# Will this change to a Trainium2 kernel pass its check?

The kernel runs 3 model parts in a row (wan, longf, mobilellm) on the 8 cores of one Trainium2 chip. It is written with Tile and Bass and kept as a source tree under src/, which a build step joins into one file. The check builds it, runs it in the instruction-level simulator with the race detector on, and compares the outputs with a reference. The source before the change passes.

## The change

~~~diff
--- a/src/schedule.py
+++ b/src/schedule.py
@@ -10,7 +10,7 @@
 from src.longf import weights as l_weights
 from src.mobilellm import attend as m_attend, down as m_down, enter as m_enter, output as m_output, plan as m_plan
 from src.mobilellm import up as m_up, weights as m_weights
-from src.wan import attention as w_attention, bias as w_bias, cross, cross_output, down, memkv, mod, norm, output, plan as w_plan, qkv, up
+from src.wan import attention as w_attention, bias as w_bias, cross, cross_output, down, memkv, mod, norm, plan as w_plan, qkv, up
 from src.wan import weights as w_weights
 from src.wan.tokens import own, rows_of
 FIRST, LAST = w_plan.STAGES[0], m_plan.STAGES[-1]
@@ -48,7 +48,6 @@
     mod.spread(kit)
     with section(kit, "cross gain") as s:
         w_bias.load_gain(kit, s)
-    output.run(kit)
     cross.run(kit)
     cross_output.run(kit)
     with section(kit, "longf loads") as s:
--- a/src/wan/cross.py
+++ b/src/wan/cross.py
@@ -1,8 +1,8 @@
 from src.common.base import ACT, ALU, AX
 from src.common.lines import section
 from src.common.warm import warm
-from src.wan.query import project
-from src.wan.wide import blocks
+from src.wan import config as C, output, query
+from src.wan.wide import Wide, blocks
 class Cross:
     def __init__(self, kit, s):
         self.kit, self.s, self.topped = kit, s, []
@@ -80,9 +80,10 @@
         self.s.finish(dve, sb[f"cmix{g}"])
 def run(kit):
     sb = kit.sb
-    with section(kit, "wan cross query and attention") as s:
-        x = Cross(kit, s)
-        project(kit, s, x)
+    with section(kit, "wan output and cross-attention") as s:
+        x, w = Cross(kit, s), query.sums(kit, s)
+        query.project(kit, s, x, w, output.run(kit, s, w))
+        co = sums(kit, s)
         warm(kit, s, 2, 14)
         x.exp(0, x.topped[0])
         ready = x.diagonals(0)
@@ -92,15 +93,29 @@
         x.exp(2, x.topped[2])
         ready = x.diagonals(1)
         x.values(0)
-        warm(kit, s, 7, 3)
         x.turn(1, ready)
+        s.pe.after(s.dve, x.mixed[0])
+        s.pe.after(s.act, x.exped[1])
+        for j in range(3):
+            co.step(0, j)
         ready = x.diagonals(2)
         x.values(1)
-        warm(kit, s, 7, 3)
+        s.pe.after(s.act, x.exped[2])
+        co.step(0, 3)
+        co.step(1, 0)
+        co.step(2, 0)
         x.turn(2, ready)
+        co.step(1, 1)
+        co.step(2, 1)
         x.values(2)
+        s.drop("w_co0", hold=True)
+        s.keep("w_co1")
         s.finish(s.dve, sb["stat"], sb["diag4"], sb["cq"])
         s.finish(s.act, sb["p2"], sb["p2_t"])
-        s.finish(s.pe, sb["memkv_all"], sb["p2"], sb["p2_t"], sb["heat"], *(sb[f"q2_t{c}"] for c in range(3)))
+        s.finish(s.pe, sb["memkv_all"], sb["p2"], sb["p2_t"], sb["heat"], *(sb[f"q2_t{c}"] for c in range(3)), *(sb[f"cmix{c}"] for c in range(3)), *kit.ps)
         s.finish(s.dve, sb["p2_t"], sb["ident"], *(sb[f"q2_t{c}"] for c in range(3)))
+BEGUN = (4, 2, 2)
+CO = (7, 0, 1)
+def sums(kit, s, opened=False):
+    return Wide(kit, s, "co", [(bank, 512 * c, 512) for c, bank in enumerate(CO)], list(range(C.KT)), lambda k: kit.sb[f"cmix{k // 4}"][:, k % 4, :], opened)
 
--- a/src/wan/cross_output.py
+++ b/src/wan/cross_output.py
@@ -3,23 +3,33 @@
 from src.common.lines import section
 from src.common.norms import moments, normalize, rsqrt, stats
 from src.common.warm import warm
-from src.wan import config as C
-from src.wan.wide import cut, wide
+from src.wan import config as C, cross
+from src.wan.wide import cut
 EMPTIER = ("act", "act", "act", "dve", "dve", "dve", "act", "dve", "act", "dve", "act", "dve")
+BANKS = (3, 4, 5, 2)
+def matmuls(kit, s):
+    w = cross.sums(kit, s, True)
+    for j in range(2, 6):
+        for c in range(3):
+            if j >= cross.BEGUN[c]:
+                w.step(c, j)
+    ends = [w.end(c, 6) for c in range(3)]
+    w.drop(True, 1)
+    return w, ends
 def run(kit):
     nc, sb = kit.nc, kit.sb
     with swap(kit, [(sb[f"h2_oth{c}"][:], sb[f"h2{c}"][:]) for c in range(3)]):
         with section(kit, "wan cross output") as s:
             pe, dve, act = s.pe, s.dve, s.act
-            s.claim(dve, sb["x2"], sb["x2_h"])
+            s.claim(dve, sb["x2"], sb["x2_h"], sb["stat"], *(sb[f"h2{c}"] for c in range(3)))
             s.claim(act, *(sb[f"h2{c}"] for c in range(3)))
-            ends = wide(kit, s, "co", list(range(C.KT)), lambda k: sb[f"cmix{k // 4}"][:, k % 4, :], hold=True, bias=False)
+            w, ends = matmuls(kit, s)
             warm(kit, s, 6, 8)
-            st, x2 = sb["stat"][:, 0:21], sb["x2"][:]
-            for c in range(3):
-                dve.after(pe, ends[c])
-                dve.did(nc.vector.tensor_tensor(out=sb["x2"][:, cut(c)], in0=kit.bank(c), in1=sb["x1"][:, cut(c)], op=ALU.add))
-                s.finish(dve, kit.ps[c // 2])
+            st, x2 = sb["stat"], sb["x2"][:]
+            for c, end in enumerate(ends):
+                dve.after(pe, end)
+                dve.did(nc.vector.tensor_tensor(out=sb["x2"][:, cut(c)], in0=w.psum(c), in1=sb["x1"][:, cut(c)], op=ALU.add))
+                s.touch(dve, cross.CO[c])
                 dve.after(dve)
                 stats(s, x2, st, c, 3)
             moments(s, st, 3)
@@ -27,14 +37,14 @@
             rsqrt(s, st[:, 20:21], st[:, 19:20], "eps6")
             dve.after(act)
             ready = [normalize(s, sb["x2_h"][:, cut(c)], sb["x2"][:, cut(c)], st[:, 18:19], st[:, 20:21]) for c in range(3)]
+            emptied = {}
             for k in range(C.KT):
                 if k % 4 == 0:
                     pe.after(dve, ready[k // 4])
-                p = kit.bank16((3 + k) % 8)[:, 0:128]
-                if k >= 8:
-                    pe.after(*emptied[k - 8])
-                else:
-                    emptied = {} if k == 0 else emptied
+                bank = BANKS[k % 4]
+                p = kit.bank16(bank)[:, 0:128]
+                if k >= 4:
+                    pe.after(*emptied[k - 4])
                 line = getattr(s, EMPTIER[k])
                 line.after(pe, pe.did(nc.tensor.transpose(p, sb["x2_h"][:, k * 128:(k + 1) * 128], sb["ident"][:])))
                 scale, shift, out = sb["mod"][:, 48 + k:49 + k], sb["mod"][:, 36 + k:37 + k], sb[f"h2{k // 4}"][:, k % 4, :]
@@ -43,8 +53,9 @@
                 else:
                     n = dve.did(nc.vector.tensor_scalar(out=out, in0=p, scalar1=scale, scalar2=shift, op0=ALU.mult, op1=ALU.add))
                 emptied[k] = (line, n)
-                s.finish(line, sb[f"h2{k // 4}"], kit.ps[(3 + k) % 8 // 2])
+                s.touch(line, bank)
+                s.finish(line, sb[f"h2{k // 4}"])
             s.finish(dve, sb["x2"], sb["x1"], sb["x2_h"], sb["stat"], sb["mod"])
             s.finish(act, sb["eps6"])
-            s.finish(pe, *(sb[f"cmix{c}"] for c in range(3)), sb["x2_h"], sb["ident"], sb["heat"])
+            s.finish(pe, *(sb[f"cmix{c}"] for c in range(3)), sb["x2_h"], sb["ident"], sb["heat"], *kit.ps)
 
--- a/src/wan/output.py
+++ b/src/wan/output.py
@@ -1,33 +1,53 @@
 from src.common.base import ACT, ALU
-from src.common.lines import section
-from src.wan.wide import blocks, cut, turn, wide
+from src.wan import config as C
+from src.wan.wide import Wide, blocks, cut, turn
 ORDER = [3 * g + h for h in range(3) for g in range(4)]
+PARTS = ((5, 0, 512), (6, 512, 512), (7, 1024, 256), (4, 1280, 256))
+TURNS = (3, 5, 6)
 def block(kit, k):
     return kit.sb[f"mix_all{k % 3}"][:, 2 * (k // 3):2 * (k // 3) + 2, :]
-def run(kit):
-    nc, sb = kit.nc, kit.sb
-    with section(kit, "wan output") as s:
-        pe, dve, act = s.pe, s.dve, s.act
-        s.claim(dve, sb["x1"], sb["x1_b"])
-        s.claim(act, *(sb[f"x1_t{c}"] for c in range(3)))
-        ends = wide(kit, s, "o", ORDER, lambda k: block(kit, k), True, 4)
-        s.refill(pe, ends[0])
-        for c in range(3):
-            dve.after(pe, ends[c])
-            dve.did(nc.vector.tensor_tensor(out=sb["x1"][:, cut(c)], in0=kit.bank(c), in1=sb["gate2"][:, cut(c)], op=ALU.mult))
-            s.finish(dve, kit.ps[c // 2])
-            dve.after(dve)
-            ready = dve.did(nc.vector.tensor_tensor(out=sb["x1_b"][:, cut(c)], in0=sb["x1"][:, cut(c)], in1=sb["x_own"][:, cut(c)], op=ALU.add))
-            pe.after(dve, ready)
-            p = kit.bank16(3 + c)
-            act.after(pe, turn(kit, s, c, sb["x1_b"], p))
-            act.did(nc.scalar.activation(sb[f"x1_t{c}"][:], blocks(p), ACT.Copy))
-            s.finish(act, kit.ps[(3 + c) // 2], sb[f"x1_t{c}"])
-        for c in range(3):
-            dve.did(nc.vector.tensor_tensor(out=sb["x1"][:, cut(c)], in0=sb["x1"][:, cut(c)], in1=sb["x_own"][:, cut(c)], op=ALU.add))
+def run(kit, s, queries):
+    nc, sb, (pe, dve, act) = kit.nc, kit.sb, (s.pe, s.dve, s.act)
+    s.claim(dve, sb["x1"], sb["x1_b"], sb["q2"], *(sb[f"q2_t{c}"] for c in range(3)))
+    s.claim(act, *(sb[f"x1_t{c}"] for c in range(3)), sb["cq"], sb["p2"], sb["p2_t"])
+    w = Wide(kit, s, "o", PARTS, ORDER, lambda k: block(kit, k))
+    w.bias()
+    w.all(0, 8)
+    ends = [w.end(i, 8) for i in range(len(PARTS))]
+    w.drop(hold=True)
+    s.refill(pe, ends[0])
+    ready = []
+    for i, end in enumerate(ends):
+        cols = w.columns(i)
+        dve.after(pe, end)
+        dve.did(nc.vector.tensor_tensor(out=sb["x1"][:, cols], in0=w.psum(i), in1=sb["gate2"][:, cols], op=ALU.mult))
+        s.touch(dve, PARTS[i][0])
         dve.after(dve)
-        for c in range(3):
-            dve.did(nc.vector.tensor_tensor(out=sb["x1"][:, cut(c)], in0=sb["x1"][:, cut(c)], in1=sb["b_co"][:, cut(c)], op=ALU.add))
-        s.finish(dve, sb["x1"], sb["x_own"], sb["gate2"], sb["b_co"])
-        s.finish(pe, *(sb[f"mix_all{h}"] for h in range(3)), sb["brow"], sb["ones_sq"], sb["x1_b"], sb["ident"])
+        ready.append(dve.did(nc.vector.tensor_tensor(out=sb["x1_b"][:, cols], in0=sb["x1"][:, cols], in1=sb["x_own"][:, cols], op=ALU.add)))
+    turned = {}
+    def turned_part(c, k, count, part, last):
+        p = kit.bank16(TURNS[c])
+        pe.after(dve, ready[part])
+        n = turn(kit, s, k, sb["x1_b"], p[:, 128 * (k % 4):], count)
+        if last:
+            act.after(pe, n)
+            turned[c] = act.did(nc.scalar.activation(sb[f"x1_t{c}"][:], blocks(p), ACT.Copy))
+            s.touch(act, TURNS[c])
+    turned_part(0, 0, 4, 0, True)
+    queries.bias()
+    turned_part(1, 4, 4, 1, True)
+    pe.after(act, turned[0])
+    queries.all(0, 2)
+    turned_part(2, 8, 2, 2, False)
+    turned_part(2, 10, 2, 3, True)
+    dve.after(dve)
+    for c in range(3):
+        dve.did(nc.vector.tensor_tensor(out=sb["x1"][:, cut(c)], in0=sb["x1"][:, cut(c)], in1=sb["x_own"][:, cut(c)], op=ALU.add))
+    dve.after(dve)
+    for c in range(3):
+        dve.did(nc.vector.tensor_tensor(out=sb["x1"][:, cut(c)], in0=sb["x1"][:, cut(c)], in1=sb["b_co"][:, cut(c)], op=ALU.add))
+    s.finish(dve, sb["x1"], sb["x_own"], sb["gate2"], sb["b_co"])
+    s.finish(pe, *(sb[f"mix_all{h}"] for h in range(3)), sb["x1_b"])
+    s.finish(act, *(sb[f"x1_t{c}"] for c in range(3)))
+    return turned
 
--- a/src/wan/plan.py
+++ b/src/wan/plan.py
@@ -1,10 +1,10 @@
 from src.common.base import BF, F32
 from src.wan.config import D, G, H, HALF, HEADS, HT, KT, TILES
-STAGES = ["w_mod", "w_ln", "w_qkv", "w_attn", "w_mix", "w_o", "w_cq", "w_cross", "w_co", "w_up", "w_down", "w_out"]
+STAGES = ["w_mod", "w_ln", "w_q", "w_qkv", "w_attn", "w_mix", "w_o", "w_cq", "w_cross", "w_co", "w_up", "w_down", "w_out"]
 BUFFERS = [
     ("cond_row", [1, 384], BF, "w_mod", "w_mod"), ("cond", [128, 3], BF, "w_mod", "w_attn"),
     ("vec_rows", [93, 128], BF, "w_mod", "w_mod"), ("vecs", [128, 93], F32, "w_mod", "w_up"),
-    ("mod_a", [128, 12], F32, "w_mod", "w_mod"), ("mod_a_row", [12, 1, 128], F32, "w_mod", "w_ln"), ("mod_a_rows", [96, 1, 128], F32, "w_mod", "w_ln"),
+    ("mod_a", [128, 12], F32, "w_mod", "w_mod"), ("mod_a_row", [12, 1, 128], F32, "w_mod", "w_q"), ("mod_a_rows", [96, 1, 128], F32, "w_mod", "w_q"),
     ("mod_b", [128, 24], F32, "w_qkv", "w_qkv"), ("mod_b_row", [12, 2, 128], F32, "w_qkv", "w_attn"), ("mod_b_rows", [96, 2, 128], F32, "w_qkv", "w_attn"),
     ("gate_rows", [12, 2, 128], BF, "w_qkv", "w_attn"),
     ("mod", [128, 72], F32, "w_mod", "w_co"),
@@ -14,14 +14,14 @@
     ("brow", [128, D], BF, "w_attn", "w_cq"), ("brow_g", [128, 768], BF, "w_mod", "w_qkv"),
     ("g_q", [128, G], BF, "w_mod", "w_qkv"), ("g_k", [128, G], BF, "w_mod", "w_qkv"), ("g_ck", [128, G], BF, "w_mod", "w_qkv"),
     ("g_cq", [128, D], BF, "w_attn", "w_cq"),
-    *((f"x_half{j}", [128, 2, D], BF, "w_mod", "w_ln") for j in range(2)), ("ln_stat", [128, 84], F32, "w_ln", "w_ln"), *((f"h_t{b}", [128, KT, 256], BF, "w_ln", "w_qkv") for b in range(2)),
-    ("cos", [128, TILES, 64], BF, "w_mod", "w_ln"), ("sin", [128, TILES, 64], BF, "w_mod", "w_ln"),
-    ("cos2", [128, TILES, 64, 2], BF, "w_ln", "w_qkv"), ("sin2", [128, TILES, 64, 2], BF, "w_ln", "w_qkv"),
-    ("raw", [128, 2, G], BF, "w_qkv", "w_qkv"), ("rope_a", [128, 2, G], BF, "w_qkv", "w_qkv"), ("rope_b", [128, 2, G], BF, "w_qkv", "w_qkv"),
-    ("rot", [128, 2, TILES, G], BF, "w_qkv", "w_qkv"), ("square", [128, 512], BF, "w_qkv", "w_cq"),
-    ("ssq", [128, 9], F32, "w_qkv", "w_qkv"), ("sum_row", [9, 128], F32, "w_qkv", "w_qkv"), ("sum_rows", [72, 128], F32, "w_qkv", "w_qkv"),
-    ("rstd", [128, 9], F32, "w_qkv", "w_qkv"), ("stat", [128, 64], F32, "w_cross", "w_co"),
-    ("diag8", [128, 8, 128], BF, "w_qkv", "w_qkv"), ("diag4", [128, 4, 128], BF, "w_cross", "w_cross"), ("diag_m", [128, 128], BF, "w_qkv", "w_qkv"),
+    *((f"x_half{j}", [128, 2, D], BF, "w_mod", "w_q") for j in range(2)), ("ln_stat", [128, 84], F32, "w_ln", "w_ln"), *((f"h_t{b}", [128, KT, 256], BF, "w_q", "w_qkv") for b in range(2)),
+    ("cos", [128, TILES, 64], BF, "w_mod", "w_q"), ("sin", [128, TILES, 64], BF, "w_mod", "w_q"),
+    ("cos2", [128, TILES, 64, 2], BF, "w_q", "w_qkv"), ("sin2", [128, TILES, 64, 2], BF, "w_q", "w_qkv"),
+    ("raw", [128, 2, G], BF, "w_q", "w_qkv"), ("rope_a", [128, 2, G], BF, "w_q", "w_qkv"), ("rope_b", [128, 2, G], BF, "w_q", "w_qkv"),
+    ("rot", [128, 2, TILES, G], BF, "w_q", "w_qkv"), ("square", [128, 512], BF, "w_q", "w_cq"),
+    ("ssq", [128, 9], F32, "w_q", "w_qkv"), ("sum_row", [9, 128], F32, "w_qkv", "w_qkv"), ("sum_rows", [72, 128], F32, "w_qkv", "w_qkv"),
+    ("rstd", [128, 9], F32, "w_qkv", "w_qkv"), ("stat", [128, 64], F32, "w_o", "w_co"),
+    ("diag8", [128, 8, 128], BF, "w_qkv", "w_qkv"), ("diag4", [128, 4, 128], BF, "w_o", "w_cross"), ("diag_m", [128, 128], BF, "w_qkv", "w_qkv"),
     *((f"k_{o}{h}", [128, 512], BF, "w_qkv", "w_attn") for h in range(HEADS) for o in ("own", "oth")),
     ("v_own", [128, TILES, G], BF, "w_qkv", "w_attn"), ("v_oth", [128, TILES, G], BF, "w_qkv", "w_attn"),
     *((f"q_t{h}", [128, 512], BF, "w_qkv", "w_attn") for h in range(HEADS)),
@@ -30,9 +30,9 @@
     *((f"mix{h}", [128, 8, 64], BF, "w_attn", "w_mix") for h in range(3)), *((f"mix_all{h}", [128, 8, 64], BF, "w_attn", "w_o") for h in range(3)),
     ("x_own", [128, D], BF, "w_attn", "w_o"), ("gate2", [128, D], BF, "w_attn", "w_o"), ("gate5", [128, D], BF, "w_attn", "l_o"),
     ("x1", [128, D], F32, "w_o", "w_up"), ("b_co", [128, D], BF, "w_attn", "w_o"), ("b_down", [128, D], BF, "w_up", "w_up"), ("x1_b", [128, D], BF, "w_o", "w_o"), *((f"x1_t{c}", [128, 4, 128], BF, "w_o", "w_cq") for c in range(3)),
-    ("q2", [128, D], BF, "w_cq", "w_cq"), *((f"q2_t{c}", [128, 4, 128], BF, "w_cq", "w_cross") for c in range(3)), ("cq", [128, 4], F32, "w_cq", "w_cross"),
-    ("p2", [128, H, 256], BF, "w_cross", "w_cross"), ("p2_t", [128, 2 * H, 128], BF, "w_cross", "w_cross"),
-    *((f"cmix{c}", [128, 4, 128], BF, "w_cross", "w_co") for c in range(3)), ("x2", [128, D], F32, "w_co", "l_o"),
+    ("q2", [128, D], BF, "w_o", "w_cq"), *((f"q2_t{c}", [128, 4, 128], BF, "w_o", "w_cross") for c in range(3)), ("cq", [128, 4], F32, "w_o", "w_cross"),
+    ("p2", [128, H, 256], BF, "w_o", "w_cross"), ("p2_t", [128, 2 * H, 128], BF, "w_o", "w_cross"),
+    *((f"cmix{c}", [128, 4, 128], BF, "w_o", "w_co") for c in range(3)), ("x2", [128, D], F32, "w_co", "l_o"),
     ("x2_h", [128, D], BF, "w_co", "w_co"), *((f"h2{o}{c}", [128, 4, 128], BF, "w_co", "w_up") for c in range(3) for o in ("", "_oth")),
     ("hid", [128, HT, 256], BF, "w_up", "l_o"), ("x2g", [128, 384], F32, "w_down", "l_o"),
     *((f"part{i}{o}", [128, HALF], BF, "w_down", "l_o") for i in range(2) for o in ("", "_oth")),
--- a/src/wan/query.py
+++ b/src/wan/query.py
@@ -1,39 +1,52 @@
 from src.common.base import ACT, ALU, AX
 from src.common.norms import rsqrt
 from src.wan import config as C
-from src.wan.wide import blocks, cut, turn, wide
-def project(kit, s, cross):
+from src.wan.wide import Wide, blocks, cut, turn
+TAIL = 6
+def sums(kit, s):
+    return Wide(kit, s, "cq", [(c, 512 * c, 512) for c in range(3)], list(range(C.KT)), lambda k: kit.sb[f"x1_t{k // 4}"][:, k % 4, :])
+def project(kit, s, cross, w, turned):
     nc, sb = kit.nc, kit.sb
     pe, dve, act = s.pe, s.dve, s.act
     total = sb["cq"][:, 3:4]
-    ends = wide(kit, s, "cq", list(range(C.KT)), lambda k: sb[f"x1_t{k // 4}"][:, k % 4, :])
-    ready, squared, turned = [], [], []
+    w.all(2, 4)
+    pe.after(act, turned[1])
+    w.all(4, C.KT - TAIL)
+    pe.after(act, turned[2])
+    ends = [w.end(c, C.KT - TAIL) for c in range(3)]
+    w.drop()
+    ready, squared, topped = [], [], []
     for c in range(3):
         dve.after(pe, ends[c])
         ready.append(dve.did(nc.vector.tensor_tensor(out=sb["q2"][:, cut(c)], in0=kit.bank(c), in1=sb["g_cq"][:, cut(c)], op=ALU.mult)))
         act.after(dve, ready[c])
         act.after(act)
         squared.append(act.did(nc.scalar.activation(sb["square"][:, 0:512], kit.bank(c), ACT.Square, accum_out=sb["cq"][:, c:c + 1])))
+    turns, scored = [], {}
     for c, bank in enumerate((3, 0, 1)):
         pe.after(dve, ready[c])
         if c:
             pe.after(act, squared[bank])
-        turned.append(turn(kit, s, c, sb["q2"], kit.bank16(bank)))
-    for c, bank in enumerate((3, 0, 1)):
-        dve.after(pe, turned[c])
+        turns.append(turn(kit, s, 4 * c, sb["q2"], kit.bank16(bank)))
+    def scores(c, bank):
+        dve.after(pe, turns[c])
         pe.after(dve, dve.did(nc.vector.tensor_copy(sb[f"q2_t{c}"][:], blocks(kit.bank16(bank)))))
         if c == 2:
             pe.after(act, squared[1])
-        turned.append(cross.scores(c))
-        if c == 1:
-            dve.after(act, squared[2])
-            act.after(dve, dve.did(nc.vector.tensor_reduce(out=total, in_=sb["cq"][:, 0:3], axis=AX.X, op=ALU.add)))
-            scaled = rsqrt(s, total, total, "eps6", 1.0 / C.D)
-    for c in range(3):
-        cross.top(c, turned[3 + c])
-        if c == 0:
-            dve.after(act, scaled)
-            dve.did(nc.vector.tensor_scalar(out=total, in0=total, scalar1=C.SCALE, scalar2=None, op0=ALU.mult))
+        scored[c] = cross.scores(c)
+    scores(0, 3)
+    scores(1, 0)
+    dve.after(act, squared[2])
+    act.after(dve, dve.did(nc.vector.tensor_reduce(out=total, in_=sb["cq"][:, 0:3], axis=AX.X, op=ALU.add)))
+    scaled = rsqrt(s, total, total, "eps6", 1.0 / C.D)
+    cross.top(0, scored[0])
+    dve.after(act, scaled)
+    dve.did(nc.vector.tensor_scalar(out=total, in0=total, scalar1=C.SCALE, scalar2=None, op0=ALU.mult))
+    dve.after(dve)
+    cross.topped.append(cross.scale(0))
+    scores(2, 1)
+    for c in range(1, 3):
+        cross.top(c, scored[c])
         dve.after(dve)
         cross.topped.append(cross.scale(c))
     s.finish(dve, sb["g_cq"])
--- a/src/wan/wide.py
+++ b/src/wan/wide.py
@@ -1,34 +1,35 @@
 from src.wan import config as C
 from src.wan.bias import bias_row
-def wide(kit, s, name, order, lhs, hold=False, tail=6, bias=True):
-    nc, views = kit.nc, {}
-    def weights(j):
-        if j // 2 not in views:
-            views[j // 2] = s.weights(f"w_{name}{j // 2}")
-        return views[j // 2]
-    def step(j, c):
-        w = weights(j)[:, j % 2, c * 512:(c + 1) * 512]
-        return nc.tensor.matmul(kit.bank(c), lhsT=lhs(order[j]), rhs=w, start=j == 0 and not bias, stop=j == C.KT - 1)
-    for c in range(3 * bias):
-        bias_row(kit, kit.bank(c), f"b_{name}", c * 512, 512)
-    for j in range(C.KT - tail):
-        for c in range(3):
-            last = step(j, c)
-        if j % 2:
-            s.pe.did(last)
-            s.drop(f"w_{name}{j // 2}", hold=hold)
-    ends = []
-    for c in range(3):
-        for j in range(C.KT - tail, C.KT):
-            last = step(j, c)
-        ends.append(s.pe.did(last))
-    for i in range((C.KT - tail) // 2, C.KT // 2):
-        s.drop(f"w_{name}{i}", hold=hold)
-    return ends
-def turn(kit, s, c, src, psum):
-    for j in range(4):
-        k = 4 * c + j
-        last = kit.nc.tensor.transpose(psum[:, j * 128:(j + 1) * 128], src[:, k * 128:(k + 1) * 128], kit.sb["ident"][:])
+class Wide:
+    def __init__(self, kit, s, name, parts, order, lhs, opened=False):
+        self.kit, self.s, self.name, self.parts, self.order, self.lhs, self.opened, self.views = kit, s, name, parts, order, lhs, opened, {}
+    def psum(self, i):
+        return self.kit.bank(self.parts[i][0])[:, 0:self.parts[i][2]]
+    def columns(self, i):
+        return slice(self.parts[i][1], self.parts[i][1] + self.parts[i][2])
+    def bias(self):
+        for i, (_, first, n) in enumerate(self.parts):
+            bias_row(self.kit, self.psum(i), f"b_{self.name}", first, n)
+        self.opened = True
+    def step(self, i, j):
+        if j // 2 not in self.views:
+            self.views[j // 2] = self.s.weights(f"w_{self.name}{j // 2}")
+        w = self.views[j // 2][:, j % 2, self.columns(i)]
+        return self.kit.nc.tensor.matmul(self.psum(i), lhsT=self.lhs(self.order[j]), rhs=w, start=j == 0 and not self.opened, stop=j == C.KT - 1)
+    def all(self, lo, hi):
+        for j in range(lo, hi):
+            for i in range(len(self.parts)):
+                self.step(i, j)
+    def end(self, i, first):
+        for j in range(first, C.KT):
+            last = self.step(i, j)
+        return self.s.pe.did(last)
+    def drop(self, hold=False, first=0):
+        for i in range(first, C.KT // 2):
+            self.s.drop(f"w_{self.name}{i}", hold=hold)
+def turn(kit, s, k, src, psum, count=4):
+    for j in range(count):
+        last = kit.nc.tensor.transpose(psum[:, j * 128:(j + 1) * 128], src[:, (k + j) * 128:(k + j + 1) * 128], kit.sb["ident"][:])
     return s.pe.did(last)
 def cut(c, n=512):
     return slice(c * n, (c + 1) * n)
~~~

## Review

The change merges the output stage, the query stage and cross-attention into one section and replaces wide by a class Wide. Which files does src hold, so that the section, claim, finish, touch, keep and drop code can be located?

~~~text
$ wc -l src/*
     1 src/NAME
   206 src/build.py
    58 src/common/arena.py
   162 src/common/attend.py
    30 src/common/base.py
    38 src/common/consts.py
    95 src/common/exchange.py
    85 src/common/lines.py
    17 src/common/norms.py
    55 src/common/stream.py
     3 src/common/warm.py
     7 src/landing.py
    38 src/longf/attend.py
     6 src/longf/config.py
   136 src/longf/down.py
    85 src/longf/enter.py
    28 src/longf/norm.py
    80 src/longf/output.py
    15 src/longf/plan.py
    70 src/longf/project.py
    21 src/longf/up.py
    15 src/longf/weights.py
     7 src/main.py
    50 src/mobilellm/attend.py
     4 src/mobilellm/config.py
    52 src/mobilellm/down.py
    41 src/mobilellm/enter.py
    39 src/mobilellm/hidden.py
    51 src/mobilellm/output.py
    24 src/mobilellm/plan.py
    91 src/mobilellm/project.py
    51 src/mobilellm/up.py
    30 src/mobilellm/weights.py
   105 src/schedule.py
    43 src/wan/attention.py
    24 src/wan/bias.py
    13 src/wan/config.py
   105 src/wan/cross.py
    49 src/wan/cross_output.py
    61 src/wan/down.py
    49 src/wan/memkv.py
   100 src/wan/mod.py
    97 src/wan/norm.py
    32 src/wan/output.py
    40 src/wan/plan.py
   146 src/wan/qkv.py
    41 src/wan/query.py
    20 src/wan/tokens.py
    51 src/wan/up.py
    27 src/wan/weights.py
    36 src/wan/wide.py
  2730 total
~~~

The listing showed src/common/lines.py with 85 lines and src/common/arena.py with 58, the likely homes of sections and memory placement. How do claim, finish, after, did, drop, refill and weights work in src/common/lines.py, and do touch and keep exist there?

~~~text
$ cat -n src/common/lines.py | sed -n '1,80p'
1	from contextlib import contextmanager
2	class Line:
3	    def __init__(self, engine, sem):
4	        self.engine, self.sem, self.n = engine, sem, 0
5	    def did(self, inst, by=1):
6	        inst.then_inc(self.sem, by)
7	        self.n += by
8	        return self.n
9	    def after(self, line, n=None):
10	        self.engine.wait_ge(line.sem, line.n if n is None else n)
11	class Section:
12	    def __init__(self, kit):
13	        nc, sem = kit.nc, kit.sems
14	        self.kit, self.done, self.loaded, self.read, self.groups, self.touched, self.recent = kit, {}, {}, {}, {}, {}, []
15	        self.pe, self.dve, self.act = Line(nc.tensor, sem["pe"]), Line(nc.vector, sem["dve"]), Line(nc.scalar, sem["act"])
16	        self.pool, self.sp = Line(nc.gpsimd, sem["pool"]), Line(nc.sync, sem["sp"])
17	    def finish(self, line, *tensors, n=None):
18	        self.done.setdefault((line.sem, line.n if n is None else n), []).extend(t[:] for t in tensors)
19	    def claim(self, line, *tensors):
20	        line.engine.clobber_nop([line.engine.lower_ap(t[:]) for t in tensors])
21	    def touch(self, line, *banks):
22	        for bank in banks:
23	            self.touched[line.sem, bank // 2] = line.n
24	    def load(self, group, tensor, parts, engine=None, reads=()):
25	        engine = engine or self.kit.nc.sync
26	        sem = self.kit.sems[group]
27	        entry = self.groups.setdefault(group, [sem, 0, []])
28	        for dst, src in parts:
29	            engine.dma_start(out=dst, in_=src).then_inc(sem, 16)
30	            entry[1] += 16
31	        entry[2] += [tensor, *reads]
32	    def weights(self, name, line=None):
33	        stream = self.kit.stream
34	        slot = stream.slot(name)
35	        if slot in self.loaded:
36	            (line or self.pe).engine.wait_ge(stream.sems[slot], self.loaded[slot])
37	        return stream.get(name)
38	    def drop(self, name, line=None, n=None, hold=False):
39	        stream, line = self.kit.stream, line or self.pe
40	        self.read[stream.slot(name)] = (line, line.n if n is None else n)
41	        stream.release(name)
42	        if not hold:
43	            self.refill()
44	    def release(self, name):
45	        self.kit.stream.release(name)
46	    def refill(self, line=None, n=None, upto=None, pace=None):
47	        stream = self.kit.stream
48	        if line:
49	            self.sp.after(line, n)
50	        while (slot := stream.free(upto)) is not None:
51	            if slot in self.read:
52	                self.sp.after(*self.read[slot])
53	            if pace and len(self.recent) >= pace:
54	                self.sp.engine.wait_ge(*self.recent[-pace])
55	            self.loaded[slot] = stream.issue(self.loaded.get(slot, 0))
56	            self.recent.append((stream.sems[slot], self.loaded[slot]))
57	    def prefetch(self, count):
58	        stream = self.kit.stream
59	        for _ in range(count):
60	            slot = stream.free(None)
61	            self.loaded[slot] = stream.issue()
62	    def keep(self, *names, line=None):
63	        stream, line = self.kit.stream, line or self.pe
64	        for name in names:
65	            self.read[stream.slot(name)] = (line, line.n)
66	    def close(self):
67	        stream = self.kit.stream
68	        for slot, (line, n) in self.read.items():
69	            if slot not in self.loaded:
70	                self.finish(line, stream.slots[slot], n=n)
71	        for (sem, pair), n in self.touched.items():
72	            self.done.setdefault((sem, n), []).append(self.kit.ps[pair][:])
73	        for line in (self.pe, self.dve, self.act, self.pool, self.sp):
74	            if line.n:
75	                self.done.setdefault((line.sem, line.n), [])
76	        for sem, n, tensors in self.groups.values():
77	            self.done.setdefault((sem, n), []).extend(t[:] for t in tensors)
78	        for slot, n in self.loaded.items():
79	            self.done.setdefault((stream.sems[slot], n), []).append(stream.slots[slot][:])
80	@contextmanager
~~~

The listing showed src/common/arena.py with 58 lines. How does it place the named buffers by stage, who may share bytes, and what are the units of kit.ps?

~~~text
$ cat -n src/common/arena.py | sed -n '1,58p'
1	from src.common.base import BF, F32, U8, nbytes
2	ARENA_BYTES = 206 * 1024
3	RING_SLOTS, SLOT_BYTES = 20, 6144
4	PAD = 64
5	FAR = 5
6	def round_up(n):
7	    return (n + PAD - 1) // PAD * PAD
8	def plan(rows, stages, base):
9	    for far in range(FAR, 0, -1):
10	        out = place(rows, stages, base, far)
11	        if not isinstance(out, str):
12	            return out
13	    raise AssertionError(out)
14	def place(rows, stages, base, far):
15	    at = {s: i for i, s in enumerate(stages)}
16	    size_of = lambda r: round_up(nbytes(r[1], r[2]))
17	    life = lambda r: at[r[4]] - at[r[3]] + 1
18	    todo = sorted(rows, key=lambda r: (life(r) < len(stages), -life(r) * size_of(r), r[0]))
19	    placed, out = [], {}
20	    for name, shape, dtype, first, last in todo:
21	        lo, hi, size = at[first], at[last], round_up(nbytes(shape, dtype))
22	        assert lo <= hi and name not in out, name
23	        best = None
24	        for offset in sorted({0, *(o + s for o, s, _, _ in placed), *(o - size for o, _, _, _ in placed)}):
25	            if offset < 0 or offset + size > base:
26	                continue
27	            gap = far
28	            for o, s, a, b in placed:
29	                if o < offset + size and offset < o + s:
30	                    gap = min(gap, a - hi if a > hi else lo - b)
31	            if gap > 0 and (best is None or gap > best[0]):
32	                best = (gap, offset)
33	        if not best:
34	            return f"{name}: no {size} bytes at {first}..{last}"
35	        placed.append((best[1], size, lo, hi))
36	        out[name] = (best[1], shape, dtype)
37	    return out
38	class Arena:
39	    def __init__(self, ctx, nc, rows, groups, stages):
40	        region = ctx.enter_context(nc.sbuf_tensor("arena", [128, ARENA_BYTES], U8))
41	        base = nc.lookup_mloc(region).addr
42	        self.ring = [
43	            nc.alloc_sbuf_tensor_at(f"ring{i}", [128, SLOT_BYTES // 2], BF, offset=base + i * SLOT_BYTES)
44	            for i in range(RING_SLOTS)
45	        ]
46	        at, self.of, named = RING_SLOTS * SLOT_BYTES, {}, {r[0]: r for r in rows}
47	        for group in groups:
48	            size = 0
49	            for name in group:
50	                _, shape, dtype, _, _ = named.pop(name)
51	                self.of[name] = nc.alloc_sbuf_tensor_at(name, list(shape), dtype, offset=base + at)
52	                size = max(size, round_up(nbytes(shape, dtype)))
53	            at += size
54	        for name, (offset, shape, dtype) in plan(list(named.values()), stages, ARENA_BYTES - at).items():
55	            self.of[name] = nc.alloc_sbuf_tensor_at(name, list(shape), dtype, offset=base + at + offset)
56	        self.ps = [ctx.enter_context(nc.psum_tensor(f"ps{i}", [128, 1024], F32)) for i in range(4)]
57	    def __getitem__(self, name):
58	        return self.of[name]
~~~

The listing showed src/common/stream.py with 55 lines, the likely home of streamed weights. How does it manage the slots and their semaphores?

~~~text
$ cat -n src/common/stream.py | sed -n '1,55p'
1	from src.common.arena import RING_SLOTS, SLOT_BYTES
2	PIECE, WHOLE = 512, None
3	LONG = 1537
4	class Load:
5	    def __init__(self, name, shape, parts, piece=PIECE):
6	        size = 2
7	        for d in shape:
8	            size *= d
9	        assert size <= SLOT_BYTES, (name, size)
10	        self.name, self.shape, self.parts, self.piece = name, shape, parts, piece
11	def pieces(dst, src, piece):
12	    n = dst.shape[-1]
13	    parts = -(-n // (piece or n))
14	    if parts == 1 or n % parts or n >= LONG:
15	        return [(dst, src)]
16	    size = n // parts
17	    at = (slice(None),) * (len(dst.shape) - 1)
18	    return [(dst[(*at, slice(i * size, (i + 1) * size))], src[(*at, slice(i * size, (i + 1) * size))]) for i in range(parts)]
19	def block(name, src, shape, piece=PIECE):
20	    return Load(name, shape, lambda view: [(view, src)], piece)
21	class Stream:
22	    def __init__(self, kit, loads):
23	        self.nc, self.slots, self.loads = kit.nc, kit.sb.ring, loads
24	        self.at = {load.name: i for i, load in enumerate(loads)}
25	        assert len(self.at) == len(loads)
26	        self.issued, self.released = 0, 0
27	        self.sems = [kit.tc.alloc_semaphore(f"slot{i}") for i in range(RING_SLOTS)]
28	    def view(self, i):
29	        load = self.loads[i]
30	        n = 1
31	        for d in load.shape:
32	            n *= d
33	        flat = self.slots[i % RING_SLOTS][:, 0:n]
34	        dims = " ".join(f"d{j}" for j in range(len(load.shape)))
35	        return flat.rearrange(f"p ({dims}) -> p {dims}", **{f"d{j}": d for j, d in enumerate(load.shape)})
36	    def issue(self, count=0):
37	        i = self.issued
38	        load = self.loads[i]
39	        for dst, src in (piece for pair in load.parts(self.view(i)) for piece in pieces(*pair, load.piece)):
40	            self.nc.sync.dma_start(out=dst, in_=src).then_inc(self.sems[i % RING_SLOTS], 16)
41	            count += 16
42	        self.issued += 1
43	        return count
44	    def slot(self, name):
45	        return self.at[name] % RING_SLOTS
46	    def free(self, upto):
47	        ready = self.issued < min(self.at[upto] if upto else len(self.loads), self.released + RING_SLOTS)
48	        return self.issued % RING_SLOTS if ready else None
49	    def release(self, name):
50	        assert self.at[name] == self.released, (name, self.loads[self.released].name)
51	        self.released += 1
52	    def get(self, name):
53	        i = self.at[name]
54	        assert self.released <= i < self.issued, (name, i, self.released, self.issued)
55	        return self.view(i)
~~~

The listing showed src/wan/cross.py with 105 lines. Which banks, tiles and waits does Cross use in scores, top, scale, exp, diagonals, turn and values?

~~~text
$ cat -n src/wan/cross.py | sed -n '1,80p'
1	from src.common.base import ACT, ALU, AX
2	from src.common.lines import section
3	from src.common.warm import warm
4	from src.wan.query import project
5	from src.wan.wide import blocks
6	class Cross:
7	    def __init__(self, kit, s):
8	        self.kit, self.s, self.topped = kit, s, []
9	        self.exped, self.emptied, self.mixed, self.turned = {}, {}, {}, {}
10	    def pair(self, g):
11	        return self.kit.pair((2, 3, 0)[g])
12	    def scores(self, g):
13	        pe, sb, p = self.s.pe, self.kit.sb, self.pair(g)
14	        for j in range(4):
15	            h = 4 * g + j
16	            keys = sb["memkv_all"][:, 2 * (h // 3):2 * (h // 3) + 2, h % 3, :]
17	            last = pe.engine.matmul(p[:, j * 256:(j + 1) * 256], lhsT=sb[f"q2_t{g}"][:, j, :], rhs=keys, start=True, stop=True)
18	        return pe.did(last)
19	    def top(self, g, scored):
20	        dve, st = self.s.dve, self.kit.sb["stat"]
21	        top = st[:, 4 * g:4 * g + 4]
22	        dve.after(self.s.pe, scored)
23	        dve.did(dve.engine.tensor_reduce(out=top, in_=self.pair(g).rearrange("p (a b) -> p a b", a=4), axis=AX.X, op=ALU.max, negate=True))
24	        self.s.touch(dve, (4, 6, 0)[g])
25	    def scale(self, g):
26	        top = self.kit.sb["stat"][:, 4 * g:4 * g + 4]
27	        return self.s.dve.did(self.s.dve.engine.tensor_scalar(out=top, in0=top, scalar1=self.kit.sb["cq"][:, 3:4], scalar2=None, op0=ALU.mult))
28	    def exp(self, g, topped):
29	        act, sb = self.s.act, self.kit.sb
30	        st, p = sb["stat"], self.pair(g)
31	        act.after(self.s.dve, topped)
32	        for j in range(4):
33	            h = 4 * g + j
34	            self.exped[g] = act.did(act.engine.activation(
35	                sb["p2"][:, h, :], p[:, j * 256:(j + 1) * 256], ACT.Exp, scale=sb["cq"][:, 3:4], bias=st[:, h:h + 1], accum_out=st[:, 12 + h:13 + h]))
36	        self.s.touch(act, (4, 6, 0)[g])
37	    def diagonals(self, g):
38	        dve, sb = self.s.dve, self.kit.sb
39	        inverse = sb["stat"][:, 24 + 4 * g:28 + 4 * g]
40	        dve.after(self.s.act, self.exped[g])
41	        dve.did(dve.engine.reciprocal(out=inverse, in_=sb["stat"][:, 12 + 4 * g:16 + 4 * g]))
42	        dve.after(dve)
43	        if g >= 1:
44	            dve.after(self.s.pe, self.turned[g - 1])
45	        for j in range(4):
46	            n = dve.did(dve.engine.tensor_scalar(out=sb["diag4"][:, j, :], in0=sb["ident"][:], scalar1=inverse[:, j:j + 1], scalar2=None, op0=ALU.mult))
47	        return n
48	    def turn(self, g, ready):
49	        pe, act, dve, sb = self.s.pe, self.s.act, self.s.dve, self.kit.sb
50	        pe.after(dve, ready)
51	        if g >= 1:
52	            pe.after(act, self.emptied[g - 1][0])
53	            pe.after(dve, self.emptied[g - 1][1])
54	        t, out = self.kit.pair(1), sb["p2_t"][:, 8 * g:8 * g + 8, :]
55	        for b in range(8):
56	            last = pe.engine.matmul(t[:, b * 128:(b + 1) * 128], lhsT=sb["p2"][:, 4 * g + b // 2, b % 2 * 128:b % 2 * 128 + 128], rhs=sb["diag4"][:, b // 2, :], start=True, stop=True)
57	            if b == 3:
58	                first = pe.did(last)
59	        self.turned[g] = pe.did(last)
60	        act.after(pe, first)
61	        a = act.did(act.engine.activation(out[:, 0:4, :], blocks(t[:, 0:512]), ACT.Copy))
62	        dve.after(pe, self.turned[g])
63	        self.s.touch(act, 2)
64	        self.emptied[g] = (a, dve.did(dve.engine.tensor_copy(out[:, 4:8, :], blocks(t[:, 512:1024]))))
65	        self.s.touch(dve, 2)
66	    def values(self, g):
67	        pe, dve, sb = self.s.pe, self.s.dve, self.kit.sb
68	        o = self.kit.bank((4, 6, 5)[g])
69	        pe.after(self.s.act, self.exped[min(g, 1)])
70	        pe.after(self.s.act, self.emptied[g][0])
71	        for j in range(4):
72	            h = 4 * g + j
73	            if j == 2:
74	                pe.after(dve, self.emptied[g][1])
75	            for t in range(2):
76	                last = pe.engine.matmul(o[:, j * 128:(j + 1) * 128], lhsT=sb["memkv_all"][:, 2 * (h // 3) + t, 3 + h % 3, :], rhs=sb["p2_t"][:, 2 * h + t, :], start=t == 0, stop=t == 1)
77	        dve.after(pe, pe.did(last))
78	        self.mixed[g] = dve.did(dve.engine.tensor_copy(sb[f"cmix{g}"][:], blocks(o)))
79	        self.s.touch(dve, (4, 6, 5)[g])
80	        self.s.finish(dve, sb[f"cmix{g}"])
~~~

Cross places scores in pairs 2, 3 and 0, turns in pair 1 (banks 2, 3) and values in banks 4, 6, 5. A ring of 20 slots requires release in load order. Hazards so far: banks 7, 0, 1 of the early co sums against the scores in pairs 3 and 0, arena lifetimes, drop order. What order of waits did the old run have?

~~~text
$ cat -n src/wan/cross.py | sed -n '80,105p'
80	        self.s.finish(dve, sb[f"cmix{g}"])
81	def run(kit):
82	    sb = kit.sb
83	    with section(kit, "wan cross query and attention") as s:
84	        x = Cross(kit, s)
85	        project(kit, s, x)
86	        warm(kit, s, 2, 14)
87	        x.exp(0, x.topped[0])
88	        ready = x.diagonals(0)
89	        x.exp(1, x.topped[1])
90	        x.turn(0, ready)
91	        warm(kit, s, 5, 4)
92	        x.exp(2, x.topped[2])
93	        ready = x.diagonals(1)
94	        x.values(0)
95	        warm(kit, s, 7, 3)
96	        x.turn(1, ready)
97	        ready = x.diagonals(2)
98	        x.values(1)
99	        warm(kit, s, 7, 3)
100	        x.turn(2, ready)
101	        x.values(2)
102	        s.finish(s.dve, sb["stat"], sb["diag4"], sb["cq"])
103	        s.finish(s.act, sb["p2"], sb["p2_t"])
104	        s.finish(s.pe, sb["memkv_all"], sb["p2"], sb["p2_t"], sb["heat"], *(sb[f"q2_t{c}"] for c in range(3)))
105	        s.finish(s.dve, sb["p2_t"], sb["ident"], *(sb[f"q2_t{c}"] for c in range(3)))
~~~

The old run issues values(0), warm 7, turn 1, values(1), warm 7, turn 2, values(2), with finishes at its end. For ln_stat and h_t, plan.py lifetimes decide: ln_stat still ends at w_ln, while the change starts h_t at w_q. Which sections of src/wan/norm.py read ln_stat, x_half and write h_t?

~~~text
$ cat -n src/wan/norm.py | sed -n '1,80p'
1	from src.common.base import ACT, ALU, EXP_SET
2	from src.common.lines import section
3	from src.common.norms import moments, normalize, rsqrt, stats
4	from src.common.warm import warm
5	from src.wan import config as C, mod
6	from src.wan.tokens import half
7	def load(kit, s, piece, engine, pid):
8	    x = kit.sb[f"x_half{piece}"]
9	    s.load(f"load_x{piece}", x, half(x, kit.ins["wan_x"], pid % 2, 2 * piece, 2), engine)
10	def load_rope(kit, s, engine, pid):
11	    for name in ("cos", "sin"):
12	        s.load("load_d", kit.sb[name], half(kit.sb[name], kit.ins[f"wan_{name}"], pid % 2, 0, 4), engine)
13	def tile(kit, i):
14	    return kit.sb[f"x_half{i // 2}"][:, i % 2, :]
15	def measure(kit):
16	    nc, sb = kit.nc, kit.sb
17	    with mod.spread_first(kit):
18	        with section(kit, "wan modulation a, norm") as s:
19	            act, dve = s.act, s.dve
20	            st = [sb["ln_stat"][:, 21 * i:21 * i + 21] for i in range(C.TILES)]
21	            ends = {}
22	            def look(i):
23	                for c in range(3):
24	                    stats(s, tile(kit, i), st[i], c, 3)
25	                moments(s, st[i], 3)
26	                act.after(dve)
27	                rsqrt(s, st[i][:, 20:21], st[i][:, 19:20], "eps6")
28	                ends[i] = act.n
29	            def divide(i):
30	                dve.after(act, ends[i])
31	                normalize(s, tile(kit, i), tile(kit, i), st[i][:, 18:19], st[i][:, 20:21])
32	            mod.vectors(kit, s)
33	            nc.scalar.preload_act_table_set(EXP_SET)
34	            warm(kit, s, 2, 8)
35	            look(0)
36	            look(1)
37	            mod.first(kit, s)
38	            divide(0)
39	            divide(1)
40	            s.finish(dve, sb["x_half0"])
41	            look(2)
42	            look(3)
43	            divide(2)
44	            divide(3)
45	            s.finish(dve, sb["x_half1"])
46	            s.finish(act, sb["ln_stat"], sb["eps6"])
47	            s.finish(s.pe, sb["heat"], kit.ps[1])
48	class Turned:
49	    def __init__(self, kit, s):
50	        self.kit, self.s, self.turned, self.emptied = kit, s, {}, {}
51	    def begin(self):
52	        kit, s = self.kit, self.s
53	        warm(kit, s, 4, 14)
54	        ready = mod.apply_first(kit, s, kit.bank(7)[:, 0:24])
55	        s.act.after(s.dve, ready)
56	        s.dve.after(s.dve, ready)
57	        s.refill(s.dve, ready, "w_cq1")
58	    def psum(self, b, k):
59	        return self.kit.bank16(4 * b + k % 4)[:, 0:256]
60	    def turn(self, b, k):
61	        kit, pe = self.kit, self.s.pe
62	        if k >= 4:
63	            pe.after(*self.emptied[b, k - 4])
64	        for a in range(2):
65	            last = kit.nc.tensor.transpose(self.psum(b, k)[:, a * 128:(a + 1) * 128], tile(kit, 2 * b + a)[:, k * 128:(k + 1) * 128], kit.sb["ident"][:])
66	        self.turned[b, k] = pe.did(last)
67	    def modulate(self, b, k):
68	        nc, sb, line, p = self.kit.nc, self.kit.sb, self.s.act if k % 5 in (0, 2) else self.s.dve, self.psum(b, k)
69	        scale, shift, out = sb["mod"][:, 12 + k:13 + k], sb["mod"][:, k:k + 1], sb[f"h_t{b}"][:, k, :]
70	        line.after(self.s.pe, self.turned[b, k])
71	        if line is self.s.dve:
72	            n = line.did(nc.vector.tensor_scalar(out=out, in0=p, scalar1=scale, scalar2=shift, op0=ALU.mult, op1=ALU.add))
73	        else:
74	            n = line.did(nc.scalar.activation(out, p, ACT.Identity, scale=scale, bias=shift))
75	        self.emptied[b, k] = (line, n)
76	        self.s.touch(line, 4 * b + k % 4)
77	    def run(self, b, ahead, step):
78	        for k in range(C.KT + ahead):
79	            if k < C.KT:
80	                self.turn(b, k)
~~~

The new stage w_q likely stands for one section of src/wan/qkv.py. Which tiles does the section of qkv.queries touch?

~~~text
$ cat -n src/wan/qkv.py | sed -n '1,80p'
1	from src.common.base import ACT, ALU
2	from src.common.exchange import gather, swap
3	from src.common.lines import section
4	from src.common.norms import rsqrt
5	from src.wan import config as C, memkv, mod, norm
6	from src.wan.bias import bias_row
7	QUERIES, KEYS = 0, 1
8	def project(kit, s, name, i, psum, step=lambda k: None):
9	    w = [s.weights(f"w_{name}{j}") for j in range(2)] if i == 0 else [kit.stream.get(f"w_{name}{j}") for j in range(2)]
10	    if name != "v":
11	        bias_row(kit, psum, f"b_{name}")
12	    for k in range(C.KT):
13	        step(k)
14	        h = kit.sb[f"h_t{i // 2}"][:, k, i % 2 * 128:i % 2 * 128 + 128]
15	        last = kit.nc.tensor.matmul(psum, lhsT=h, rhs=w[k // 6][:, k % 6, :], start=name == "v" and k == 0, stop=k == C.KT - 1)
16	    n = s.pe.did(last)
17	    if i == C.TILES - 1:
18	        s.drop(f"w_{name}0", hold=True)
19	        s.drop(f"w_{name}1", hold=True)
20	        if name != "v":
21	            s.refill(upto="w_cq1")
22	    return n
23	def rotate(kit, s, which, i, psum, gain, n=None):
24	    nc, sb, dve, act = kit.nc, kit.sb, s.dve, s.act
25	    at = 4 * which + i
26	    act.after(s.pe, n)
27	    act.after(act)
28	    act.did(nc.scalar.activation(sb["square"][:, 0:C.G], psum, ACT.Square, accum_out=sb["ssq"][:, at:at + 1]))
29	    dve.after(act)
30	    raw = sb["raw"][:, i % 2, :]
31	    dve.did(nc.vector.tensor_tensor(out=raw, in0=psum, in1=sb[gain][:], op=ALU.mult))
32	    s.touch(dve, i)
33	    pairs = lambda x: x.rearrange("p (h f a) -> p h f a", h=3, a=2)
34	    cos = sb["cos2"][:, i, :, :].unsqueeze(1).to_broadcast([128, 3, 64, 2])
35	    dve.after(dve)
36	    a, b = sb["rope_a"][:, i % 2, :], sb["rope_b"][:, i % 2, :]
37	    dve.did(nc.vector.tensor_tensor(out=pairs(a), in0=pairs(raw), in1=cos, op=ALU.mult))
38	    for x in range(2):
39	        sin = sb["sin2"][:, i, :, x].unsqueeze(1).to_broadcast([128, 3, 64])
40	        dve.did(nc.vector.tensor_tensor(out=pairs(b)[:, :, :, x], in0=pairs(raw)[:, :, :, 1 - x], in1=sin, op=ALU.mult))
41	    dve.after(dve)
42	    dve.did(nc.vector.tensor_tensor(out=sb["rot"][:, which, i, :], in0=a, in1=b, op=ALU.add))
43	def rotated(kit, s, name, which, gain):
44	    for i in range(C.TILES):
45	        p = kit.bank(i)[:, 0:C.G]
46	        project(kit, s, name, i, p)
47	        rotate(kit, s, which, i, p, gain)
48	    rotated_all(kit, s, gain)
49	def rotated_all(kit, s, gain):
50	    sb = kit.sb
51	    s.finish(s.pe, sb["h_t0"], sb["h_t1"], sb["ones_sq"], sb["brow_g"])
52	    s.finish(s.act, sb["square"], sb["ssq"])
53	    s.finish(s.dve, sb["raw"], sb["rope_a"], sb["rope_b"], sb["rot"], sb[gain], sb["cos2"], sb["sin2"])
54	def queries(kit):
55	    with section(kit, "wan queries") as s:
56	        tiles, at, left = norm.Turned(kit, s), [kit.bank(i)[:, 0:C.G] for i in range(C.TILES)], iter(range(C.KT))
57	        def turn(k):
58	            if k % 2 == 0 and (j := next(left, None)) is not None:
59	                tiles.turn(1, j)
60	                tiles.modulate(1, j)
61	        tiles.begin()
62	        tiles.run(0, 3, lambda: None)
63	        for _ in range(2):
64	            turn(0)
65	        tiles.wait(0)
66	        project(kit, s, "q", 0, at[0], turn)
67	        project(kit, s, "q", 1, at[1], turn)
68	        tiles.finish()
69	        norm.rope_tables(kit, s)
70	        rotate(kit, s, QUERIES, 0, at[0], "g_q", s.pe.n - 1)
71	        rotate(kit, s, QUERIES, 1, at[1], "g_q")
72	        tiles.wait(1)
73	        for i in range(2, C.TILES):
74	            project(kit, s, "q", i, at[i])
75	            rotate(kit, s, QUERIES, i, at[i], "g_q")
76	        rotated_all(kit, s, "g_q")
77	def keys(kit):
78	    nc, sb = kit.nc, kit.sb
79	    with gather(kit, [(sb["sum_rows"][:], sb["sum_row"][:]), mod.rows(kit, "mod_b")], "R p f -> S (R p) f"):
80	        with section(kit, "wan keys") as s:
~~~

In src/wan/norm.py and src/wan/qkv.py, ln_stat appears in measure's section, while x_half is read and h_t written in the queries section, which fits w_q. Line 57 of norm.py and line 21 of qkv.py stop their own refills before w_cq1. Which lines refill, drop, keep or prefetch?

~~~text
$ grep -rnE 'refill\(|\.drop\(|\.keep\(|prefetch\(|\.release\(|ln_stat|\.weights\(' src
src/wan/down.py:15:    matmuls(kit, s, 1, 1, [kit.bank(4)[:, 0:384]], [s.weights("w_down1_0")], ((0, 0, AHEAD),))
src/wan/down.py:16:    s.keep("w_down1_0")
src/wan/down.py:22:            views = [s.weights(f"w_down{half}_{i}") for i in range(5)]
src/wan/down.py:32:            s.keep(*(f"w_down{half}_{i}" for i in range(5)))
src/wan/down.py:37:        self.views = [s.weights(name) for name in self.names]
src/wan/down.py:57:            self.s.drop(name, hold=True)
src/wan/norm.py:20:            st = [sb["ln_stat"][:, 21 * i:21 * i + 21] for i in range(C.TILES)]
src/wan/norm.py:46:            s.finish(act, sb["ln_stat"], sb["eps6"])
src/wan/norm.py:57:        s.refill(s.dve, ready, "w_cq1")
src/wan/output.py:14:        s.refill(pe, ends[0])
src/wan/plan.py:17:    *((f"x_half{j}", [128, 2, D], BF, "w_mod", "w_ln") for j in range(2)), ("ln_stat", [128, 84], F32, "w_ln", "w_ln"), *((f"h_t{b}", [128, KT, 256], BF, "w_ln", "w_qkv") for b in range(2)),
src/wan/mod.py:14:    views = [s.weights(n) for n in names]
src/wan/mod.py:21:        s.drop(n, hold=True)
src/wan/wide.py:7:            views[j // 2] = s.weights(f"w_{name}{j // 2}")
src/wan/wide.py:19:            s.drop(f"w_{name}{j // 2}", hold=hold)
src/wan/wide.py:26:        s.drop(f"w_{name}{i}", hold=hold)
src/wan/up.py:17:                views[b] = [s.weights(f"w_up{b}_{i}") for i in range(2)]
src/wan/up.py:43:                s.refill(pe, n)
src/wan/up.py:49:                    s.drop(f"w_up{m // 4}_{i}", hold=m > 11)
src/wan/memkv.py:8:        w = s.weights(f"w_{name}{i}")
src/wan/memkv.py:12:        s.drop(f"w_{name}{i}", hold=True)
src/wan/qkv.py:9:    w = [s.weights(f"w_{name}{j}") for j in range(2)] if i == 0 else [kit.stream.get(f"w_{name}{j}") for j in range(2)]
src/wan/qkv.py:18:        s.drop(f"w_{name}0", hold=True)
src/wan/qkv.py:19:        s.drop(f"w_{name}1", hold=True)
src/wan/qkv.py:21:            s.refill(upto="w_cq1")
src/mobilellm/down.py:6:    views, ends = [s.weights(f"{name}{i}") for i in range(3)], []
src/mobilellm/down.py:26:            s.drop(f"m_keep{i}")
src/mobilellm/down.py:45:                s.drop(f"m_send{i}")
src/mobilellm/output.py:16:            views = [s.weights(f"m_o{a}") for a in range(3)]
src/mobilellm/output.py:35:                s.drop(f"m_o{i}", hold=True)
src/mobilellm/output.py:48:            s.keep(*(f"m_up{k}" for k in OWN))
src/mobilellm/project.py:66:        self.s.refill(upto="m_send0")
src/mobilellm/up.py:25:        s.refill(*ready[C.BLOCKS])
src/mobilellm/up.py:48:            s.drop(f"m_up{k}", hold=True)
src/mobilellm/hidden.py:18:                self.views[k] = self.s.weights(f"m_up{k}")
src/schedule.py:23:        s.prefetch(2)
src/schedule.py:26:        s.prefetch(2)
src/common/lines.py:41:        stream.release(name)
src/common/lines.py:43:            self.refill()
src/common/lines.py:45:        self.kit.stream.release(name)
(63 lines in all)
~~~

Ring slots follow from the load order. In which order does src/wan/weights.py list the loads, with what indices for w_o, w_cq and w_co?

~~~text
$ cat -n src/wan/weights.py | sed -n '1,27p'
1	from src.common.base import ds
2	from src.common.stream import WHOLE, Load, block
3	from src.wan.config import D, G, HALF, UP_BLOCKS
4	def loads(kit):
5	    ins, out = kit.ins, []
6	    rows = lambda src, k, n: src[k * 128:(k + n) * 128].rearrange("(k p) c -> p k c", p=128)
7	    def grouped(name):
8	        w = ins[f"wan_w_{name}"]
9	        return [block(f"w_{name}{i}", rows(w, 6 * i, 6), (6, G)) for i in range(2)]
10	    w_a, w_b = (ins["wan_w_mod"][:, ds(kit.pid_sp % 2 * n + at, n)] for at, n in ((0, D), (3072, 2 * D)))
11	    first = [block(f"w_mod_a{k // 2}", rows(w_a, k, n), (n, D)) for k, n in ((0, 2), (2, 1))]
12	    rest = [block(f"w_mod_b{k}", rows(w_b, k, 1), (1, 2 * D)) for k in range(3)]
13	    out += first + grouped("q") + grouped("k") + grouped("ck") + rest + grouped("v") + grouped("cv")
14	    w_o = ins["wan_w_o"][:, :].rearrange("(g h p) c -> p g h c", h=3, p=128)
15	    out += [block(f"w_o{i}", w_o[:, i % 2 * 2:i % 2 * 2 + 2, i // 2, :], (2, D)) for i in range(6)]
16	    for name in ("cq", "co"):
17	        out += [block(f"w_{name}{i}", rows(ins[f"wan_w_{name}"], 2 * i, 2), (2, D), WHOLE) for i in range(6)]
18	    for b, (c, n) in enumerate(UP_BLOCKS):
19	        out += [block(f"w_up{b}_{i}", rows(ins["wan_w_up"], 6 * i, 6)[:, :, c:c + n], (6, n)) for i in range(2)]
20	    w = ins["wan_w_down"]
21	    for half in range(2):
22	        cols = slice(half * HALF, (half + 1) * HALF)
23	        out += [block(f"w_down{half}_{i}", rows(w, 4 * i, 4)[:, :, cols], (4, HALF), WHOLE) for i in range(4)]
24	        last = lambda view, cols=cols: [(view[:, 0, :], w[2048:2176, cols]), (view[64:128, 1, :], w[2176:2240, cols])]
25	        out.append(Load(f"w_down{half}_4", (2, HALF), last))
26	    assert all(isinstance(x, Load) for x in out)
27	    return out
~~~

The load order gives w_o 15 to 20, w_cq 21 to 26, w_co 27 to 32, and output.py's refill reaches w_co0, so slot 7 loads inside the merged section and close skips its PE read. Slot 7 may be refilled next in the section of src/wan/up.py, where line 43 holds a refill after pe. Which waits stand before the first refill there, and which banks does it use?

~~~text
$ cat -n src/wan/up.py | sed -n '1,51p'
1	from src.common.base import ACT, ALU
2	from src.common.lines import section
3	from src.wan import config as C
4	from src.wan.wide import cut
5	EARLY = 8
6	def block(m):
7	    return slice(64, 128) if m == C.HT - 1 else slice(0, 128)
8	def run(kit):
9	    nc, sb = kit.nc, kit.sb
10	    with section(kit, "wan up") as s:
11	        pe, act = s.pe, s.act
12	        freed = {}
13	        views = {}
14	        def weights(m):
15	            b = m // 4
16	            if b not in views:
17	                views[b] = [s.weights(f"w_up{b}_{i}") for i in range(2)]
18	            return views[b]
19	        def half(m, t):
20	            w, p = weights(m), kit.bank(m % 8)[block(m), 128 * t:128 * t + 128]
21	            x = "h2_oth" if t else "h2"
22	            at = m % 4 * 128
23	            for k in range(C.KT):
24	                cols = slice(at, at + (64 if m == C.HT - 1 else 128))
25	                last = nc.tensor.matmul(p, lhsT=w[k // 6][:, k % 6, cols], rhs=sb[f"{x}{k // 4}"][:, k % 4, :], start=k == 0, stop=k == C.KT - 1)
26	            return pe.did(last)
27	        for c in range(3):
28	            s.dve.did(nc.vector.tensor_tensor(out=sb["x1"][:, cut(c)], in0=sb["b_down"][:, cut(c)], in1=sb["gate5"][:, cut(c)], op=ALU.mult))
29	        s.dve.after(s.dve)
30	        for c in range(3):
31	            s.dve.did(nc.vector.tensor_tensor(out=sb["x2"][:, cut(c)], in0=sb["x2"][:, cut(c)], in1=sb["x1"][:, cut(c)], op=ALU.add))
32	        s.finish(s.dve, sb["x1"], sb["x2"], sb["gate5"], sb["b_down"])
33	        for m in range(C.HT):
34	            if m >= 8:
35	                pe.after(act, freed[m - 8])
36	            if m >= EARLY:
37	                half(m, 0)
38	            elif m == 0:
39	                for early in range(EARLY):
40	                    half(early, 0)
41	            n = half(m, 1)
42	            if m == 0:
43	                s.refill(pe, n)
44	            act.after(pe, n)
45	            rows = block(m)
46	            freed[m] = act.did(nc.scalar.activation(sb["hid"][rows, m, :], kit.bank(m % 8)[rows, 0:256], ACT.Gelu_apprx_tanh, bias=sb["vecs"][rows, 72 + m:73 + m]))
47	            if m % 4 == 3 or m == C.HT - 1:
48	                for i in range(2):
49	                    s.drop(f"w_up{m // 4}_{i}", hold=m > 11)
50	        s.finish(act, sb["hid"], sb["vecs"], *kit.ps)
51	        s.finish(pe, *(sb[f"h2{o}{c}"] for c in range(3) for o in ("", "_oth")))
~~~

In src/wan/up.py the refill of line 43 waits for pe after m 0, and slot 7's next load lies behind it, which closes the slot 7 hazard, since PE ran its w_co0 reads earlier. The memory question needs lifetimes. Which rows of src/wan/plan.py are live at w_o?

~~~text
$ cat -n src/wan/plan.py | sed -n '1,40p'
1	from src.common.base import BF, F32
2	from src.wan.config import D, G, H, HALF, HEADS, HT, KT, TILES
3	STAGES = ["w_mod", "w_ln", "w_qkv", "w_attn", "w_mix", "w_o", "w_cq", "w_cross", "w_co", "w_up", "w_down", "w_out"]
4	BUFFERS = [
5	    ("cond_row", [1, 384], BF, "w_mod", "w_mod"), ("cond", [128, 3], BF, "w_mod", "w_attn"),
6	    ("vec_rows", [93, 128], BF, "w_mod", "w_mod"), ("vecs", [128, 93], F32, "w_mod", "w_up"),
7	    ("mod_a", [128, 12], F32, "w_mod", "w_mod"), ("mod_a_row", [12, 1, 128], F32, "w_mod", "w_ln"), ("mod_a_rows", [96, 1, 128], F32, "w_mod", "w_ln"),
8	    ("mod_b", [128, 24], F32, "w_qkv", "w_qkv"), ("mod_b_row", [12, 2, 128], F32, "w_qkv", "w_attn"), ("mod_b_rows", [96, 2, 128], F32, "w_qkv", "w_attn"),
9	    ("gate_rows", [12, 2, 128], BF, "w_qkv", "w_attn"),
10	    ("mod", [128, 72], F32, "w_mod", "w_co"),
11	    ("mem", [128, D], BF, "w_mod", "w_qkv"), ("mem_t", [128, KT, 128], BF, "w_qkv", "w_qkv"),
12	    ("mk", [128, G], BF, "w_qkv", "w_qkv"), ("memkv", [128, 6, 128], BF, "w_qkv", "w_o"),
13	    ("memkv_all", [128, 8, 6, 128], BF, "w_qkv", "w_cross"),
14	    ("brow", [128, D], BF, "w_attn", "w_cq"), ("brow_g", [128, 768], BF, "w_mod", "w_qkv"),
15	    ("g_q", [128, G], BF, "w_mod", "w_qkv"), ("g_k", [128, G], BF, "w_mod", "w_qkv"), ("g_ck", [128, G], BF, "w_mod", "w_qkv"),
16	    ("g_cq", [128, D], BF, "w_attn", "w_cq"),
17	    *((f"x_half{j}", [128, 2, D], BF, "w_mod", "w_ln") for j in range(2)), ("ln_stat", [128, 84], F32, "w_ln", "w_ln"), *((f"h_t{b}", [128, KT, 256], BF, "w_ln", "w_qkv") for b in range(2)),
18	    ("cos", [128, TILES, 64], BF, "w_mod", "w_ln"), ("sin", [128, TILES, 64], BF, "w_mod", "w_ln"),
19	    ("cos2", [128, TILES, 64, 2], BF, "w_ln", "w_qkv"), ("sin2", [128, TILES, 64, 2], BF, "w_ln", "w_qkv"),
20	    ("raw", [128, 2, G], BF, "w_qkv", "w_qkv"), ("rope_a", [128, 2, G], BF, "w_qkv", "w_qkv"), ("rope_b", [128, 2, G], BF, "w_qkv", "w_qkv"),
21	    ("rot", [128, 2, TILES, G], BF, "w_qkv", "w_qkv"), ("square", [128, 512], BF, "w_qkv", "w_cq"),
22	    ("ssq", [128, 9], F32, "w_qkv", "w_qkv"), ("sum_row", [9, 128], F32, "w_qkv", "w_qkv"), ("sum_rows", [72, 128], F32, "w_qkv", "w_qkv"),
23	    ("rstd", [128, 9], F32, "w_qkv", "w_qkv"), ("stat", [128, 64], F32, "w_cross", "w_co"),
24	    ("diag8", [128, 8, 128], BF, "w_qkv", "w_qkv"), ("diag4", [128, 4, 128], BF, "w_cross", "w_cross"), ("diag_m", [128, 128], BF, "w_qkv", "w_qkv"),
25	    *((f"k_{o}{h}", [128, 512], BF, "w_qkv", "w_attn") for h in range(HEADS) for o in ("own", "oth")),
26	    ("v_own", [128, TILES, G], BF, "w_qkv", "w_attn"), ("v_oth", [128, TILES, G], BF, "w_qkv", "w_attn"),
27	    *((f"q_t{h}", [128, 512], BF, "w_qkv", "w_attn") for h in range(HEADS)),
28	    ("prob_wide", [128, 3, 1024], BF, "w_attn", "w_attn"), ("prob_t_wide", [128, 3, 1024], BF, "w_attn", "w_attn"),
29	    ("diag", [128, 3, 2, 128], BF, "w_attn", "m_attn"), ("att_stat", [128, 24], F32, "w_attn", "m_attn"),
30	    *((f"mix{h}", [128, 8, 64], BF, "w_attn", "w_mix") for h in range(3)), *((f"mix_all{h}", [128, 8, 64], BF, "w_attn", "w_o") for h in range(3)),
31	    ("x_own", [128, D], BF, "w_attn", "w_o"), ("gate2", [128, D], BF, "w_attn", "w_o"), ("gate5", [128, D], BF, "w_attn", "l_o"),
32	    ("x1", [128, D], F32, "w_o", "w_up"), ("b_co", [128, D], BF, "w_attn", "w_o"), ("b_down", [128, D], BF, "w_up", "w_up"), ("x1_b", [128, D], BF, "w_o", "w_o"), *((f"x1_t{c}", [128, 4, 128], BF, "w_o", "w_cq") for c in range(3)),
33	    ("q2", [128, D], BF, "w_cq", "w_cq"), *((f"q2_t{c}", [128, 4, 128], BF, "w_cq", "w_cross") for c in range(3)), ("cq", [128, 4], F32, "w_cq", "w_cross"),
34	    ("p2", [128, H, 256], BF, "w_cross", "w_cross"), ("p2_t", [128, 2 * H, 128], BF, "w_cross", "w_cross"),
35	    *((f"cmix{c}", [128, 4, 128], BF, "w_cross", "w_co") for c in range(3)), ("x2", [128, D], F32, "w_co", "l_o"),
36	    ("x2_h", [128, D], BF, "w_co", "w_co"), *((f"h2{o}{c}", [128, 4, 128], BF, "w_co", "w_up") for c in range(3) for o in ("", "_oth")),
37	    ("hid", [128, HT, 256], BF, "w_up", "l_o"), ("x2g", [128, 384], F32, "w_down", "l_o"),
38	    *((f"part{i}{o}", [128, HALF], BF, "w_down", "l_o") for i in range(2) for o in ("", "_oth")),
39	    *((f"y0_{h}", [128, HALF], BF, "w_down", "l_down") for h in ("lo", "hi")),
40	]
~~~

With the change, the merged section's tiles all start by w_o and end at w_o or later, so those that plan places get disjoint bytes. Does the check agree that no hazard fires?

## Verdict

1. The change merges output, query and cross-attention, and starts the co sums in banks 7, 0, 1 before values end.
2. Memory: the merged section's tiles now all start by w_o and end at w_o or later, so those that plan places get disjoint bytes. ln_stat stays in measure (norm.py 20, 46).
3. Banks: bank 7 waits for exped[1], banks 0 and 1 for exped[2], with dve's top earlier. Banks 4 to 7 wait for ready and turned before scores. Warm 2 lies behind dve's wait for squared[2], warm 5 behind diagonals(0).
4. cmix0 waits for mixed[0]. BEGUN (4, 2, 2) resumes each sum at its next j, and start=True falls on j 0 alone.
5. Ring: w_co0 (27, slot 7) loads inside the section and lines.py 69 skips its PE read. The next load of slot 7 (47) stands behind up.py 43, which waits for a later PE instruction. This weighs most and comes out ordered.
6. Slots 1 to 6 reload after PE's read (lines.py 52). Releases keep load order.
7. Finishes cover ps by PE, touches cover dve and act. Not read, among others: warm.py, build.py; their effect is likely unchanged.

Forecast: passes.

## The check

~~~text
tile_stack_wan_longf_mobilellm.py: 49 modules, 2633 lines
Relative error of output 0 in the simulator: 2.555e-03
Relative error of output 1 in the simulator: 5.157e-03
Relative error of output 2 in the simulator: 6.198e-03
1 passed
~~~

## What the pass rests on

The check agreed: it passed with relative errors 2.555e-03, 5.157e-03 and 6.198e-03. The early co sums read on PE the cmix0 that dve writes, so that wait is the candidate. Which lines of the changed src/wan/cross.py stand between values(0) and the first co.step, and which of their waits reach mixed[0]?

~~~text
$ cat -n src/wan/cross.py | sed -n '81,121p'
81	def run(kit):
82	    sb = kit.sb
83	    with section(kit, "wan output and cross-attention") as s:
84	        x, w = Cross(kit, s), query.sums(kit, s)
85	        query.project(kit, s, x, w, output.run(kit, s, w))
86	        co = sums(kit, s)
87	        warm(kit, s, 2, 14)
88	        x.exp(0, x.topped[0])
89	        ready = x.diagonals(0)
90	        x.exp(1, x.topped[1])
91	        x.turn(0, ready)
92	        warm(kit, s, 5, 4)
93	        x.exp(2, x.topped[2])
94	        ready = x.diagonals(1)
95	        x.values(0)
96	        x.turn(1, ready)
97	        s.pe.after(s.dve, x.mixed[0])
98	        s.pe.after(s.act, x.exped[1])
99	        for j in range(3):
100	            co.step(0, j)
101	        ready = x.diagonals(2)
102	        x.values(1)
103	        s.pe.after(s.act, x.exped[2])
104	        co.step(0, 3)
105	        co.step(1, 0)
106	        co.step(2, 0)
107	        x.turn(2, ready)
108	        co.step(1, 1)
109	        co.step(2, 1)
110	        x.values(2)
111	        s.drop("w_co0", hold=True)
112	        s.keep("w_co1")
113	        s.finish(s.dve, sb["stat"], sb["diag4"], sb["cq"])
114	        s.finish(s.act, sb["p2"], sb["p2_t"])
115	        s.finish(s.pe, sb["memkv_all"], sb["p2"], sb["p2_t"], sb["heat"], *(sb[f"q2_t{c}"] for c in range(3)), *(sb[f"cmix{c}"] for c in range(3)), *kit.ps)
116	        s.finish(s.dve, sb["p2_t"], sb["ident"], *(sb[f"q2_t{c}"] for c in range(3)))
117	BEGUN = (4, 2, 2)
118	CO = (7, 0, 1)
119	def sums(kit, s, opened=False):
120	    return Wide(kit, s, "co", [(bank, 512 * c, 512) for c, bank in enumerate(CO)], list(range(C.KT)), lambda k: kit.sb[f"cmix{k // 4}"][:, k % 4, :], opened)
~~~

Line 94 issues diagonals(1) before values(0), so turn(1)'s wait for ready stops short of mixed[0], and its emptied[0] waits are older on dve too. The waits for exped are covered by ready and emptied[1]. Line 97 is thus the lone order found for cmix0. Does the check fail without line 97?

Line 97 of src/wan/cross.py makes PE wait for mixed[0], dve's copy of bank 4 into cmix0, before co.step(0, 0) to co.step(0, 2) read cmix0 as lhsT. PE's waits there for ready from diagonals(1), emptied[0] and exped[1] count work that precedes or does not include that copy. Without it PE's read and dve's write of cmix0 are unordered. The race detector should likely report a RaceCondition on cmix0 between the matmul and the tensor_copy; if PE reads first, the read check may instead find the bytes of an older tensor.

~~~diff
--- a/src/wan/cross.py
+++ b/src/wan/cross.py
@@ -94,7 +94,6 @@
         ready = x.diagonals(1)
         x.values(0)
         x.turn(1, ready)
-        s.pe.after(s.dve, x.mixed[0])
         s.pe.after(s.act, x.exped[1])
         for j in range(3):
             co.step(0, j)
~~~

The check should fail with a data race: a RaceCondition on cmix0 between dve's tensor_copy and PE's co matmul is likely, with a bad read of cmix0 as the less likely first message.

~~~text
tile_stack_wan_longf_mobilellm.py: 49 modules, 2632 lines
E   concourse.bass_interp.WorkerRaceCondition: Worker process crashed during simulation: 1 (exit code 1), 2 (exit code 1), 3 (exit code 1), 4 (exit code 1), 5 (exit code 1), 6 (exit code 1), 7 (exit code 1), 8 (exit code 1)
E   Worker 1 raised bass_rust.RaceCondition: Single-core race (core 0)
E   READ(timed_kernel/cmix0_202) without proper synchronization with prior op WRITE(timed_kernel/cmix0_202) which is DVE instruction #202, but this READ is only synchronized with DVE instructions through #201.
E   Prior Instruction I-2617 : DVE TensorCopy wait:S[pe]>=131 out=[dt.bfloat16@timed_kernel/cmix0_202_set:[[512, 128], [1, 512]]] in=[dt.float32@ps2_set:[[1024, 128], [1, 512]]]  update:S[dve]++1 layer=timed_kernel
E   Current Instruction I-2635 :  PE Matmult wait:S[slot7]>=32 out=[dt.float32@ps3_set+512:[[1024, 128], [1, 512]]] in=[dt.bfloat16@timed_kernel/ring7_101_set:[[3072, 128], [1, 512]], dt.bfloat16@timed_kernel/cmix0_202_set:[[512, 128], [1, 128]]] start_tensor_calc=True stop_tensor_calc=False tile_size=(128, 128) tile_position=(0, 0)  layer=timed_kernel
E   Prior WRITE AP: PhysicalAccessPattern(ap=[[512, 128], [1, 512]], offset=0, dtype=dt.bfloat16, dynamic_ap_info=None, memref='timed_kernel/cmix0_202', memsetref='timed_kernel/cmix0_202_set', shape_register=None, bass_ap=None)
E   Current READ AP: PhysicalAccessPattern(ap=[[512, 128], [1, 128]], offset=0, dtype=dt.bfloat16, dynamic_ap_info=None, memref='timed_kernel/cmix0_202', memsetref='timed_kernel/cmix0_202_set', shape_register=None, bass_ap=None)
E   Shadow view of prior WRITE:1160
E   Shadow view of current READ:1163
E   Prior Instruction Traceback:
E     File "test_sim_stack_wan_longf_mobilellm.py", line 1161, in test_tile_stack_wan_longf_mobilellm
E       _rtest()
E     File "test_sim_stack_wan_longf_mobilellm.py", line 867, in test_tile_stack_wan_longf_mobilellm
E       _ret = tile_stack_wan_longf_mobilellm_kernel(tc, ins, outs)
E     File "src/main.py:7, in tile_stack_wan_longf_mobilellm_kernel
E       schedule__run(tc, ins, outs)
E     File "src/schedule.py:102, in schedule__run
E       schedule__wan_layer(kit, y0)
E     File "src/schedule.py:51, in schedule__wan_layer
E       wan_cross__run(kit)
E     File "src/wan/cross.py:95, in wan_cross__run
E       x.values(0)
E     File "src/wan/cross.py:78, in values
E       self.mixed[g] = dve.did(dve.engine.tensor_copy(sb[f"cmix{g}"][:], wan_wide__blocks(o)))
E   Current Instruction Traceback:
E     File "test_sim_stack_wan_longf_mobilellm.py", line 1161, in test_tile_stack_wan_longf_mobilellm
E       _rtest()
E     File "test_sim_stack_wan_longf_mobilellm.py", line 867, in test_tile_stack_wan_longf_mobilellm
E       _ret = tile_stack_wan_longf_mobilellm_kernel(tc, ins, outs)
E     File "src/main.py:7, in tile_stack_wan_longf_mobilellm_kernel
E       schedule__run(tc, ins, outs)
E     File "src/schedule.py:102, in schedule__run
E       schedule__wan_layer(kit, y0)
E     File "src/schedule.py:51, in schedule__wan_layer
E       wan_cross__run(kit)
E     File "src/wan/cross.py:99, in wan_cross__run
E       co.step(0, j)
E     File "src/wan/wide.py:18, in step
E       return self.kit.nc.tensor.matmul(self.psum(i), lhsT=self.lhs(self.order[j]), rhs=w, start=j == 0 and not self.opened, stop=j == wan_config__KT - 1)
E   caused by RuntimeError: in instruction I-2635: OpDebugInfo(OpDebugInfoData { op_name: None, tensorizer_id: None, filename: Some("tile_stack_wan_longf_mobilellm.py"), lineno: Some(924), bass_funcname: Some("wan_wide__Wide.step"), kernel_name: Some("test_tile_stack_wan_longf_mobilellm:timed_kernel"), 
E   (The other workers' errors are in this exception's `raised`, and on stderr.)
1 failed
~~~

## Why

In src/wan/cross.py the changed kernel starts the co sums inside the section whose dve copies fill cmix0, and `s.pe.after(s.dve, x.mixed[0])` puts PE's first reads of cmix0 behind that copy on semaphore dve. With that line alone removed, the run failed with RaceCondition: the matmul's read of cmix0 was synchronized with DVE instructions through #201, while the write was #202. The runs do not isolate the other orders, such as the bank waits, the arena's placement or the reload of ring slot 7. In the source before the change, which passed, the copy into cmix0 was listed in `finish` and the co sums read it in a later section; in the changed version, which passed, both stood in one section with a wait on semaphore dve between them, and where that wait was gone the read raced.

Read before the verdict: src/common/lines.py:1-80, src/common/arena.py:1-58, src/common/stream.py:1-55, src/wan/cross.py:1-80, src/wan/cross.py:80-105, src/wan/norm.py:1-80, src/wan/qkv.py:1-80, src/wan/weights.py:1-27, src/wan/up.py:1-51, src/wan/plan.py:1-40.
